# Will this change to a Trainium2 kernel pass its check?

The kernel runs 3 model parts in a row (unet, mamba780, pythia1b) on the 8 cores of one Trainium2 chip. It is written with Tile and Bass and kept as a source tree under src/, which a build step joins into one file. The check builds it, runs it in the instruction-level simulator with the race detector on, and compares the outputs with a reference. The source before the change passes.

## The change

~~~diff
--- a/src/pythia/plan.py
+++ b/src/pythia/plan.py
@@ -17,7 +17,7 @@
     ("upb", (P, UP, TOK), F32), ("hid", (P, UP, TOK), BF), ("eye8", (P, 128), BF)])
 PLAN += pack("MA", 0, [("rv", (P, 8, 2 * TOK), F32), ("po", (P, CHUNKS, TOK), F32), ("ysl", (P, 2, TOK), F32),
                           ("y2s", (TOK, HEAD), BF), ("smx", (TOK, 4), F32)])
-L_K, L_Q, L_V, L_VP, L_UP0, L_UP1, L_PO, L_DN0, L_DN1 = range(MAMBA_LOADS, MAMBA_LOADS + 9)
+L_K, L_Q, L_V, L_UP0, L_UP1, L_VP, L_PO, L_DN0, L_DN1 = range(MAMBA_LOADS, MAMBA_LOADS + 9)
 def _thirds(dst, src, cuts):
     return [(dst[:, a:b], src[:, a:b]) for a, b in zip(cuts, cuts[1:])]
 def _rows(x):
@@ -25,15 +25,16 @@
 def early(k):
     past = k.ins["pythia1b_k_past"].rearrange("b o s e -> s (b o) e")
     return [_thirds(k.sb["kp"], past, (0, 8, 16, 24))]
-def resident(k, names):
-    past = k.ins["pythia1b_v_past"].rearrange("b o s e -> s (b o) e")
-    return [_thirds(k.sb["vp"], past, (0, 8, 16, 24)) if x == "p" else _thirds(k.sb[f"pw{x}"], _rows(k.ins[f"pythia1b_w_{x}"]), (0, 6, 11, 16)) for x in names]
+def attention(k):
+    return [_thirds(k.sb[f"pw{x}"], _rows(k.ins[f"pythia1b_w_{x}"]), (0, 6, 11, 16)) for x in "kqv"]
 def up(k, half):
     cuts = (0, 3, 6, 8) if half == 0 else (8, 11, 14, 16)
     return [_thirds(k.sb["wup"], _rows(k.ins["pythia1b_w_up"]), cuts)]
 def last(k):
+    past = k.ins["pythia1b_v_past"].rearrange("b o s e -> s (b o) e")
     o, dn = _rows(k.ins["pythia1b_w_o"]), _rows(k.ins["pythia1b_w_down"])
     w = k.sb["pwo"]
-    out = [[(w[:, 0], o[:, 0]), (w[:, 1, 0:1024], o[:, 1, 0:1024]), (w[:, 1, 1024:2048], o[:, 1, 1024:2048])]]
+    out = [_thirds(k.sb["vp"], past, (0, 8, 16, 24))]
+    out += [[(w[:, 0], o[:, 0]), (w[:, 1, 0:1024], o[:, 1, 0:1024]), (w[:, 1, 1024:2048], o[:, 1, 1024:2048])]]
     return out + [_thirds(k.sb["wdown"], dn, cuts) for cuts in ((0, 2, 3, 4), (4, 6, 7, 8))]
 
--- a/src/schedule.py
+++ b/src/schedule.py
@@ -50,7 +50,7 @@
     after_gather(k, 4)
     output.own_rows(k, y0)
     stream.issue(k, mamba.L_O, mamba.output_loads(k))
-    stream.issue(k, pythia.L_K, pythia.resident(k, "kqvp"))
+    stream.issue(k, pythia.L_K, pythia.attention(k))
     stream.issue(k, pythia.L_UP0, pythia.up(k, 0))
     stream.issue(k, pythia.L_UP1, pythia.up(k, 1))
 def mamba_layer(k, y0):
@@ -123,7 +123,7 @@
     load_table(k, SQRT)
     k.sp.wait_ge(k.sem("mo.xp"), 1)
     k.sp.wait_ge(k.sem("mg.r24"), 64)
-    stream.issue(k, pythia.L_PO, pythia.last(k))
+    stream.issue(k, pythia.L_VP, pythia.last(k))
     m_output.sum24(k, b[6], b[7])
     rows.partial_pe(k, 0, b[3])
     p_norm.mean(k, b[7])
~~~

## Review

The diff moves the load of tile vp from the resident list issued beside kqv to the later list issued at L_VP, and renumbers L_UP0, L_UP1 and L_VP. This read is to find out where plan.py packs vp and its neighbours and how the load numbers are defined.

~~~text
$ cat -n src/pythia/plan.py | sed -n '1,60p'
1	from src.common.arena import pack
2	from src.common.kernel import BF, F32, P
3	from src.mamba.plan import L_KP, LOADS as MAMBA_LOADS
4	from src.pythia.config import CHUNKS, HEAD, NROWS, OWN, TOK, UP
5	PLAN = pack("PK", 0, [("kT", (P, 2, TOK, 128), BF), ("pwq", (P, CHUNKS, HEAD), BF), ("pwk", (P, CHUNKS, HEAD), BF), ("pwv", (P, CHUNKS, HEAD), BF),
6	                      ("vp", (P, TOK, HEAD), BF)])
7	PLAN += pack("MA", 0, [("kp", (P, TOK, HEAD), BF)])
8	PLAN += pack("UW", 0, [("wup", (P, CHUNKS, 128 * UP), BF)])
9	PLAN += [("wdown", (P, UP, 2048), BF, "MW", 0), ("pwo", (P, 2, 2048), BF, "MW", 32768)]
10	PLAN += pack("SPARE", 3712, [("prow", (NROWS, 128), BF), ("pcol", (P, NROWS), F32), ("rot", (64, 64), BF)])
11	PLAN += pack("UA", 1280, [("y2row", (TOK, 2048), BF)])
12	PLAN += pack("UA", 6400, [
13	    ("xT", (P, CHUNKS, TOK), BF), ("ha", (P, CHUNKS, TOK), BF), ("hm", (P, CHUNKS, TOK), BF), ("pgain", (P, 4, CHUNKS, TOK), BF), ("pt1", (P, CHUNKS, TOK), BF),
14	    ("xf", (P, OWN, TOK), F32), ("xsq", (P, OWN, TOK), BF), ("xh", (P, OWN, TOK), BF), ("rsb", (P, TOK), F32), ("lnm", (P, TOK), F32), ("lnr", (P, TOK), F32),
15	    ("dgs", (TOK, TOK), F32), ("qk", (P, 2, 2, TOK), BF), ("vT", (P, 2, TOK), F32), ("prod", (P, 2, TOK), F32), ("sS", (P, TOK), F32),
16	    ("pe1", (TOK, 130), BF), ("pT", (P, TOK), BF), ("dg2", (TOK, 2, TOK), F32), ("rp", (P, 2, TOK), F32), ("mixT", (P, 2, TOK), BF),
17	    ("upb", (P, UP, TOK), F32), ("hid", (P, UP, TOK), BF), ("eye8", (P, 128), BF)])
18	PLAN += pack("MA", 0, [("rv", (P, 8, 2 * TOK), F32), ("po", (P, CHUNKS, TOK), F32), ("ysl", (P, 2, TOK), F32),
19	                          ("y2s", (TOK, HEAD), BF), ("smx", (TOK, 4), F32)])
20	L_K, L_Q, L_V, L_VP, L_UP0, L_UP1, L_PO, L_DN0, L_DN1 = range(MAMBA_LOADS, MAMBA_LOADS + 9)
21	def _thirds(dst, src, cuts):
22	    return [(dst[:, a:b], src[:, a:b]) for a, b in zip(cuts, cuts[1:])]
23	def _rows(x):
24	    return x.rearrange("(k p) n -> p k n", p=128)
25	def early(k):
26	    past = k.ins["pythia1b_k_past"].rearrange("b o s e -> s (b o) e")
27	    return [_thirds(k.sb["kp"], past, (0, 8, 16, 24))]
28	def resident(k, names):
29	    past = k.ins["pythia1b_v_past"].rearrange("b o s e -> s (b o) e")
30	    return [_thirds(k.sb["vp"], past, (0, 8, 16, 24)) if x == "p" else _thirds(k.sb[f"pw{x}"], _rows(k.ins[f"pythia1b_w_{x}"]), (0, 6, 11, 16)) for x in names]
31	def up(k, half):
32	    cuts = (0, 3, 6, 8) if half == 0 else (8, 11, 14, 16)
33	    return [_thirds(k.sb["wup"], _rows(k.ins["pythia1b_w_up"]), cuts)]
34	def last(k):
35	    o, dn = _rows(k.ins["pythia1b_w_o"]), _rows(k.ins["pythia1b_w_down"])
36	    w = k.sb["pwo"]
37	    out = [[(w[:, 0], o[:, 0]), (w[:, 1, 0:1024], o[:, 1, 0:1024]), (w[:, 1, 1024:2048], o[:, 1, 1024:2048])]]
38	    return out + [_thirds(k.sb["wdown"], dn, cuts) for cuts in ((0, 2, 3, 4), (4, 6, 7, 8))]
~~~

Lines 5 to 6 of src/pythia/plan.py place vp last in pack PK, and line 20 gives the load numbers. This read of the second part of src/schedule.py is to find out what stands around the issue at L_PO.

~~~text
$ cat -n src/schedule.py | sed -n '81,160p'
81	    k.pool.wait_ge(k.sem("mj.pe"), 6)
82	    rows.residual(k)
83	    output.send_rows(k, y0)
84	    rows.repeat(k)
85	    for x in (2, 3, 4):
86	        m_conv.taps(k, x)
87	    load_table(k, SILU)
88	    for x in range(5):
89	        m_conv.activate(k, x)
90	    ssd.link(k, b[7])
91	    proj.gate(k, b[6], 1, "mg.z", 1)
92	    gate.copy_z(k, 1, b[6])
93	    ssd.turn(k)
94	    ssd.values(k)
95	    k.pe.wait_ge(k.sem("mf.ac"), 16)
96	    proj.gate(k, b[6], 0, "mg.z", 2)
97	    gate.copy_z(k, 0, b[6])
98	    gate.silu(k, 2)
99	    k.pe.wait_ge(k.sem("mf.ac"), 18)
100	    ssd.states(k, b[7], b[0])
101	    for c in (1, 0):
102	        gate.silu(k, c)
103	    ssd.inside(k, 2, b[4])
104	    ssd.carried(k, 2, b[7])
105	    gate.gate(k, 2, b[4])
106	    ssd.inside(k, 1, b[5])
107	    ssd.carried_pe(k, 1, b[0])
108	    ssd.inside(k, 0, b[3])
109	    gate.turn(k, 2, b[6])
110	    ssd.carried_dve(k, 1, b[0])
111	    m_output.partial24(k, b[7])
112	    k.pe.wait_ge(k.sem("mg.t"), 2)
113	    k.pe.wait_ge(k.sem("ms.dv"), 13)
114	    m_output.residual_rows(k, b[4], b[6])
115	    m_output.residual_turn(k, b[0])
116	    for c, bank, out in ((1, b[5], b[1]), (0, b[3], b[2])):
117	        gate.gate(k, c, bank)
118	        gate.turn(k, c, out)
119	    rows.squares_send(k)
120	    p_prep.gains(k)
121	def pythia_layer(k):
122	    b = k.ps
123	    load_table(k, SQRT)
124	    k.sp.wait_ge(k.sem("mo.xp"), 1)
125	    k.sp.wait_ge(k.sem("mg.r24"), 64)
126	    stream.issue(k, pythia.L_PO, pythia.last(k))
127	    m_output.sum24(k, b[6], b[7])
128	    rows.partial_pe(k, 0, b[3])
129	    p_norm.mean(k, b[7])
130	    p_norm.variance(k, b[7])
131	    rows.partial_pe(k, 1, b[4])
132	    load_table(k, EXP)
133	    p_norm.affine(k, 0, "ha")
134	    p_norm.affine(k, 1, "hm")
135	    p_output.begin(k)
136	    for i, bank in enumerate((b[7], b[0], b[1])):
137	        p_qkv.project(k, i, bank)
138	    p_qkv.finish(k, (b[7], b[0], b[1]), b[2])
139	    p_attention.scores(k, b[2], b[0])
140	    p_attention.softmax(k, b[0])
141	    ffn.up(k, b[6], range(0, 4))
142	    rows.partial_pe(k, 2, b[5])
143	    k.pe.wait_ge(k.sem("pq.dv"), 4)
144	    p_attention.turn(k, b[1], b[2])
145	    p_attention.mix(k, b[7])
146	    ffn.up(k, b[6], range(4, 8))
147	    load_table(k, GELU)
148	    m_output.squares_scale(k)
149	    rows.partial_send(k, 0, (b[3], b[4], b[5]))
150	    ffn.gelu(k, b[6])
151	    p_output.partial(k, b[0])
152	    p_output.send(k, b[0])
153	    k.sp.wait_ge(k.sem("un.own"), 16)
154	    on_rank0_wait(k, "un.rows", GAIN)
155	def last_rows(k, y1):
156	    b = k.ps
157	    rows.rounded(k, k.pe, 0)
158	    for x in range(3, 9):
159	        rows.partial_pe(k, x, b[x - 2])
160	    rows.partial_send(k, 1, (b[1], b[2], b[3]))
~~~

Line 20 of src/pythia/plan.py defines nine load numbers. This search is to find out which lines of src/ use L_VP, L_UP0, L_UP1, L_PO, L_DN0, L_DN1, L_K, L_Q, L_V, the resident function or the stream module.

~~~text
$ grep -rnE 'L_VP|L_UP|L_PO|L_DN|L_K\b|L_Q\b|L_V\b|resident|stream\.' src
src/pythia/output.py:4:from src.pythia.plan import L_DN0, L_DN1, L_PO
src/pythia/output.py:14:    pe.wait_ge(ring(k, L_PO), TURN * (L_PO // RING + 1))
src/pythia/output.py:19:    for load in (L_DN0, L_DN1):
src/pythia/plan.py:20:L_K, L_Q, L_V, L_VP, L_UP0, L_UP1, L_PO, L_DN0, L_DN1 = range(MAMBA_LOADS, MAMBA_LOADS + 9)
src/pythia/plan.py:28:def resident(k, names):
src/pythia/attention.py:4:from src.pythia.plan import L_VP
src/pythia/attention.py:50:    pe.wait_ge(ring(k, L_VP), TURN * (L_VP // RING + 1))
src/pythia/ffn.py:4:from src.pythia.plan import L_UP0, L_UP1
src/pythia/ffn.py:8:    for load in (L_UP0, L_UP1):
src/pythia/qkv.py:4:from src.pythia.plan import L_K, L_Q, L_V
src/pythia/qkv.py:5:WEIGHTS = (("pwq", L_Q), ("pwk", L_K), ("pwv", L_V))
src/schedule.py:14:    stream.issue(k, 0, weights[0 : unet.L_C2])
src/schedule.py:25:    stream.issue(k, unet.L_C2, weights[unet.L_C2 : unet.L_K])
src/schedule.py:28:    stream.issue(k, unet.L_K, weights[unet.L_K :])
src/schedule.py:33:    stream.issue(k, mamba.L_Z, mamba.loads(k))
src/schedule.py:34:    stream.issue(k, pythia.L_KP, pythia.early(k))
src/schedule.py:52:    stream.issue(k, mamba.L_O, mamba.output_loads(k))
src/schedule.py:53:    stream.issue(k, pythia.L_K, pythia.resident(k, "kqvp"))
src/schedule.py:54:    stream.issue(k, pythia.L_UP0, pythia.up(k, 0))
src/schedule.py:55:    stream.issue(k, pythia.L_UP1, pythia.up(k, 1))
src/schedule.py:126:    stream.issue(k, pythia.L_PO, pythia.last(k))
src/unet/plan.py:57:L_C1, L_C2, L_Q, L_QS, L_K, L_KS, L_V, L_VS, L_O = 0, 3, 6, 7, 8, 9, 10, 11, 12
src/unet/qkv.py:5:from src.unet.plan import L_K, L_KS, L_Q, L_QS, L_V, L_VS
src/unet/qkv.py:11:    loaded(k, L_Q)
src/unet/qkv.py:12:    loaded(k, L_K)
src/unet/qkv.py:33:    loaded(k, L_V)
~~~

Lines 53 to 55 and 126 of src/schedule.py issue the loads, and src/pythia/attention.py line 50 waits for L_VP by a ring semaphore. Hazards to settle: ring counts mixed by two loads in flight, the sp engine blocking, and bytes of vp. This read asks how src/common/stream.py issues and throttles.

~~~text
$ cat -n src/common/stream.py | sed -n '1,60p'
1	RING = 8
2	TURN = 48
3	def ring(k, i):
4	    return k.sem(f"w{i % RING}")
5	def issue(k, first, loads):
6	    for i, parts in enumerate(loads, first):
7	        assert len(parts) == 3
8	        if i >= RING:
9	            k.sp.wait_ge(ring(k, i), TURN * (i // RING))
10	        for dst, src in parts:
11	            k.sp.dma_start(out=dst, in_=src).then_inc(ring(k, i), 16)
~~~

The search listed src/pythia/attention.py line 50 as the wait with L_VP. This read is to find out which engine reads vp, under which waits, and what else on that engine stands ahead.

~~~text
$ cat -n src/pythia/attention.py | sed -n '1,70p'
1	from src.common.kernel import ACT, ALU, AXIS, BF
2	from src.common.stream import RING, TURN, ring
3	from src.pythia.config import PAST, SCALE, TOK
4	from src.pythia.plan import L_VP
5	def scores(k, bank_t, bank):
6	    s, pe, v, ap, dv, qk = k.sb, k.pe, k.dve, k.sem("pa.pe"), k.sem("pa.dv"), k.sb["qk"]
7	    v.wait_ge(k.sem("pq.dv"), 3)
8	    v.scalar_tensor_tensor(s["prod"][:], qk[:, 0], SCALE, qk[:, 1], ALU.mult, ALU.mult).then_inc(dv, 1)
9	    pe.wait_ge(k.sem("pq.dv"), 3)
10	    pe.wait_ge(k.sem("pk.ac"), 6)
11	    for b in range(TOK):
12	        for m in range(2):
13	            mm = pe.matmul(bank_t[:, b : b + 1], s["kT"][:, m, b], qk[:, 0, m, b : b + 1], start=(b + m == 0), stop=(b == TOK - 1 and m == 1), skip_group_check=True)
14	    mm.then_inc(ap, 1)
15	    v.wait_ge(ap, 1)
16	    v.tensor_copy(s["sS"][:], bank_t[:, 0:TOK]).then_inc(dv, 1)
17	    pe.wait_ge(dv, 1)
18	    for m in range(2):
19	        pe.matmul(bank[0:TOK, PAST : PAST + 1], s["prod"][:, m], s["ones_f"][:, 0:1], start=(m == 0), stop=(m == 1))
20	    pe.wait_ge(dv, 2)
21	    pe.transpose(bank[0:TOK, 0:PAST], s["sS"][:], s["eye"][:]).then_inc(ap, 1)
22	def softmax(k, bank):
23	    s, v, a, ap, dv, mx = k.sb, k.dve, k.act, k.sem("pa.pe"), k.sem("pa.dv"), k.sb["smx"]
24	    v.wait_ge(ap, 2)
25	    v.tensor_reduce(mx[:, 0:1], bank[0:TOK, 0 : PAST + 1], AXIS.X, ALU.max, negate=True).then_inc(dv, 1)
26	    a.wait_ge(dv, 3)
27	    a.activation(s["pe1"][:, 0 : PAST + 1], bank[0:TOK, 0 : PAST + 1], ACT.Exp, bias=mx[:, 0:1], accum_out=mx[:, 1:2]).then_inc(k.sem("pa.ac"), 1)
28	    v.wait_ge(k.sem("pa.ac"), 1)
29	    v.reciprocal(mx[:, 2:3], mx[:, 1:2]).then_inc(dv, 1)
30	    v.wait_ge(dv, 4)
31	    eye = s["eye"][0:TOK, 0:TOK]
32	    v.tensor_scalar(s["dg2"][:, 0], eye, mx[:, 2:3], None, ALU.mult).then_inc(dv, 1)
33	    v.scalar_tensor_tensor(s["dg2"][:, 1], eye, mx[:, 2:3], s["pe1"][:, PAST : PAST + 1].to_broadcast([TOK, TOK]), ALU.mult, ALU.mult).then_inc(dv, 1)
34	def turn(k, bank_p, bank_d):
35	    s, pe, v, ap, dv = k.sb, k.pe, k.dve, k.sem("pa.pe"), k.sem("pa.dv")
36	    pe.wait_ge(k.sem("pa.ac"), 1)
37	    pe.transpose(bank_p[:].bitcast(BF)[:, 0:TOK], s["pe1"][:, 0:PAST], s["eye_bf"][0:TOK, 0:TOK]).then_inc(ap, 1)
38	    v.wait_ge(ap, 3)
39	    v.tensor_copy(s["pT"][:], bank_p[:].bitcast(BF)[:, 0:TOK]).then_inc(dv, 1)
40	    pe.wait_ge(dv, 6)
41	    pe.matmul(bank_d[:, 0 : 2 * TOK], s["ones_f"][0:TOK, :], s["dg2"][:].rearrange("p i t -> p (i t)")).then_inc(ap, 1)
42	    v.wait_ge(ap, 4)
43	    v.tensor_copy(s["rp"][:].rearrange("p i t -> p (i t)"), bank_d[:, 0 : 2 * TOK]).then_inc(dv, 1)
44	    v.wait_ge(dv, 8)
45	    v.wait_ge(k.sem("pq.dv"), 4)
46	    v.tensor_tensor(s["vT"][:], s["vT"][:], s["rp"][:, 1].unsqueeze(1).to_broadcast([128, 2, TOK]), ALU.mult).then_inc(dv, 1)
47	def mix(k, bank):
48	    s, pe, v, ap, dv = k.sb, k.pe, k.dve, k.sem("pa.pe"), k.sem("pa.dv")
49	    pe.wait_ge(dv, 7)
50	    pe.wait_ge(ring(k, L_VP), TURN * (L_VP // RING + 1))
51	    for m in range(2):
52	        for b in range(TOK):
53	            mm = pe.matmul(bank[:, TOK * m + b : TOK * m + b + 1], s["vp"][:, b, 128 * m : 128 * m + 128], s["pT"][:, b : b + 1],
54	                           start=(m + b == 0), stop=(m * b == TOK - 1), skip_group_check=True)
55	    mm.then_inc(ap, 1)
56	    v.wait_ge(ap, 5)
57	    v.wait_ge(dv, 9)
58	    src = bank[:, 0 : 2 * TOK].rearrange("p (m t) -> p m t", m=2)
59	    v.tensor_tensor(s["prod"][:], src, s["rp"][:, 0].unsqueeze(1).to_broadcast([128, 2, TOK]), ALU.mult).then_inc(dv, 1)
60	    v.wait_ge(dv, 10)
61	    v.tensor_tensor(s["mixT"][:], s["prod"][:], s["vT"][:], ALU.add).then_inc(dv, 1)
~~~

Line 3 of src/pythia/plan.py takes MAMBA_LOADS from src/mamba/plan.py, whose lines were not yet shown. This read is to find out the value of LOADS and of L_KP and where the mamba tiles lie.

~~~text
$ cat -n src/mamba/plan.py | sed -n '1,60p'
1	from concourse import bass
2	from src.common.arena import pack
3	from src.common.kernel import BF, F32, P
4	from src.mamba.config import BC, CH, CHUNKS, DT, DT_END, EXTRA, LAST, MINE, ROWS, U, WIDTH, Z
5	from src.unet.plan import LOADS as UNET_LOADS
6	KC = CHUNKS + EXTRA
7	PLAN = pack("CONST", 4096, [("tri", (P, 128), F32), ("ones_f", (P, 128), F32), ("mask4", (P, 512), BF), ("mask_f", (P, 512), F32)])
8	PLAN += pack("MW", 0, [("win", (P, KC, WIDTH), BF)])
9	PLAN += pack("CONST", 1632, [("tri_bf", (P, 128), BF), ("dah", (P, 18), BF), ("dal", (P, 18), BF), ("gT24", (P, 3, 32), BF)])
10	PLAN += pack("MO", 0, [("wor", (P, 3, CH), BF)])
11	PLAN += pack("UG", 0, [("rx", (ROWS, 3, CH), BF), ("r24", (96, 2, CH), BF), ("link", (P, 384), BF), ("put2", (P, 2, 128), BF), ("pb", (P, 2, CH), BF),
12	                       ("ssg24", (LAST, 8), F32), ("ssg", (P, 8, 3), F32)])
13	PLAN += pack("UG", 9216, [("yb", (P, 3, 512), BF)])
14	PLAN += pack("UG", 15360, [("p24", (96, 512), BF)])
15	PLAN += pack("MA", 7680, [("rb", (P, 3, CH), BF)])
16	PLAN += pack("UA", 6400, [
17	    ("E", (P, 18, 128), BF), ("vald", (P, 3, MINE), BF), ("vald2", (P, 2, MINE), BF), ("S1", (P, MINE), BF), ("S2", (P, MINE), BF),
18	    ("ysum", (P, 2, MINE), F32)])
19	PLAN += pack("UA", 19456, [("wcol", (P, 10), BF), ("pick", (P, 80), BF)])
20	PLAN += pack("UA", 2560, [("xrow", (LAST, CH), BF), ("xres", (P, 12, LAST), BF)])
21	PLAN += pack("MA", 0, [("sq", (P, CHUNKS, 384), BF)])
22	PLAN += pack("MA", 0, [("sz", (P, 3, MINE), BF), ("mg", (P, 3, MINE), BF), ("gT", (P, 3, 384), BF), ("sqj", (P, MINE), BF)])
23	PLAN += pack("MA", 7680, [("Rb", (P, 384), F32), ("uS", (P, 5, 392), BF), ("valT", (P, 3, 384), BF), ("putT", (P, 384), BF), ("getT", (P, 384), BF)])
24	PLAN += pack("MA", 16992, [
25	    ("dg", (P, 20, 128), BF), ("dskip", (P, 3, 128), BF), ("mvrow", (17, 128), BF), ("trow", (4, 640), BF), ("brow3", (1, 18), BF),
26	    ("gcol", (P, 17), F32), ("tapc", (P, 20), F32), ("b18", (P, 18), F32), ("skc", (P, 3), F32), ("rst", (P, 3), F32),
27	    ("dx", (P, 18), F32), ("dl", (P, 18), F32), ("dt", (P, 18), F32), ("da", (P, 18), F32), ("na", (P, 6), F32), ("nrl", (P, 18), F32),
28	    ("tot", (P, 18), F32), ("er", (P, 18), F32), ("de", (P, 18), F32), ("et", (P, 18), F32), ("ssq", (P, 3), F32),
29	    ("rs", (P, 3), F32), ("rs24", (24, 1), F32), ("pickx", (P, 80), F32)])
30	PLAN += pack("UG", 12288, [("pb2", (P, CH), BF)])
31	FIRST = UNET_LOADS
32	L_Z, L_ZX, L_U, L_UX, L_BC, L_BCX, L_KP, L_O = range(FIRST, FIRST + 8)
33	LOADS = FIRST + 8
34	def _rows(dst, src):
35	    by = src.rearrange("(r q) n -> r q n", q=160)
36	    return [(dst[:, 0:8], src.rearrange("(r q) n -> q r n", q=160)[0:128])] + [(dst[:, 8 + h], by[:, 128 + h : 160 : 2]) for h in range(2)]
37	def _extra(dst, src):
38	    last = src[1408:1440].rearrange("(c h) n -> c h n", h=2)
39	    return [(dst[:, 10], src[1280:1408]), (dst[0:96, 11], src[1440:1536]), (dst[0:16, 12:14], last)]
40	def loads(k):
41	    win, w = k.sb["win"], {x: k.ins[f"mamba780_w_{x}"] for x in "zu"}
42	    mine = w["u"][:, bass.ds(k.rank(k.sp) * MINE, MINE)]
43	    out = []
44	    for at, n, src in ((Z, MINE, w["z"]), (U, MINE, mine), (BC, 256, w["u"][:, 3072:3328])):
45	        out += [_rows(win[:, :, at : at + n], src[0:1280]), _extra(win[:, :, at : at + n], src)]
46	    return out
47	def dt_loads(k):
48	    dst, src = k.sb["win"][:, :, DT:DT_END], k.ins["mamba780_w_dt"]
49	    for out, in_ in _rows(dst, src[0:1280]) + _extra(dst, src):
50	        k.pool.dma_start(out=out, in_=in_).then_inc(k.sem("w.dt"), 16)
51	def output_loads(k):
52	    by = k.ins["mamba780_w_o"].rearrange("(m p) n -> p m n", p=128)
53	    return [[(k.sb["wor"][:, m], by[:, m]) for m in range(3)]]
54	def vectors(k):
55	    s, ins = k.sb, {x: k.ins[f"mamba780_{x}"] for x in ("g_a", "taps", "dt_bias", "a_log", "skip", "g_o")}
56	    g, r = ins["g_a"], s["mvrow"]
57	    by = g[0:1280].rearrange("(r q) -> r q", q=160)
58	    out = [(r[0:8, :], by[:, 0:128], False)]
59	    out += [(r[8 + h : 9 + h, :].rearrange("o (r c) -> o r c", r=8), by[:, 128 + h : 160 : 2].unsqueeze(0), True) for h in range(2)]
60	    out += [(r[10:11, :], g[1280:1408].unsqueeze(0), False), (r[11:12, 0:96], g[1440:1536].unsqueeze(0), False)]
~~~

Line 1 of src/pythia/plan.py imports pack from src/common/arena.py. This read is to find out how regions such as PK, MA, UW and MW are placed and whether tiles that share bytes are ordered by the arena.

~~~text
$ cat -n src/common/arena.py | sed -n '1,60p'
1	from contextlib import contextmanager
2	from src.common.kernel import BF, F32, P
3	BASE, END = 16512, 229344
4	SIZES = dict(CONST=8192, UW=33280, UG=23040, UA=19968, MO=9216, PK=49152, MA=27648, MW=29568, YT=7680, SPARE=4960)
5	START, _at = {}, BASE
6	for _name, _size in SIZES.items():
7	    START[_name] = _at
8	    _at += _size
9	assert _at <= END, _at
10	def pack(region, byte, tensors):
11	    rows = []
12	    for name, shape, dtype in tensors:
13	        size = 2 if dtype == BF else 4
14	        for n in shape[1:]:
15	            size *= n
16	        rows.append((name, shape, dtype, region, byte))
17	        byte += (size + 31) // 32 * 32
18	    assert byte <= SIZES[region], (region, name, byte)
19	    return rows
20	def place(k, plan):
21	    for name, shape, dtype, region, byte in plan:
22	        k.sb[name] = k.nc.alloc_sbuf_tensor_at(name, list(shape), dtype, offset=START[region] + byte)
23	def banks(k):
24	    for i in range(8):
25	        k.ps[i] = k.nc.alloc_psum_tensor(f"bank{i}", [P, 512], F32)
26	@contextmanager
27	def section(k, name, dram=(), engines=("pe", "act", "dve", "pool", "sp")):
28	    k.sb.touched, k.ps.touched, done = frozenset(), frozenset(), {}
29	    with k.tc.tile_critical(name=name, done=done):
30	        yield
31	        tiles = [t[:] for t in (*(k.sb[n] for n in sorted(k.sb.touched)), *(k.ps[i] for i in sorted(k.ps.touched)), *dram)]
32	        for e in engines:
33	            fin = k.sem(f"{name}.{e}")
34	            getattr(k, e).nop().then_inc(fin, 1)
35	            done[(fin, 1)] = tiles
~~~

src/common/stream.py lines 8 to 11 make sp wait for load i minus 8 before load i; lines 47 to 50 of src/pythia/attention.py put the wait for vp on pe ahead of output.partial. Open: a cycle through mo.xp or mg.r24. Who increments and waits for these?

~~~text
$ grep -rnE 'mo\.xp|mg\.r24|k\.sp\b|\bsp\.|ring\(|loaded\(|"w[0-9{]|f"w' src
src/mamba/output.py:11:    mm.then_inc(k.sem("mo.xp"), 1)
src/mamba/output.py:13:    a.wait_ge(k.sem("mo.xp"), 1)
src/mamba/output.py:25:    mm.then_inc(k.sem("mo.xp"), 1)
src/mamba/output.py:26:    a.wait_ge(k.sem("mo.xp"), 2)
src/mamba/output.py:37:    pe.wait_ge(ring(k, L_O), TURN * (L_O // RING + 1))
src/mamba/output.py:46:    how = dict(remote_sem=k.sem("mg.r24"), local_sem=k.sem("mg.l"))
src/mamba/output.py:58:    pe.wait_ge(k.sem("mg.r24"), 64)
src/mamba/output.py:64:    v.wait_ge(k.sem("mg.r24"), 64)
src/mamba/rows.py:58:    k.sp.wait_ge(k.sem("mr.y"), j + 1)
src/mamba/rows.py:60:        k.sp.dma_start(out=dst, in_=src).then_inc(k.sem("mo.own"), 16)
src/mamba/plan.py:42:    mine = w["u"][:, bass.ds(k.rank(k.sp) * MINE, MINE)]
src/mamba/prep.py:61:        v.wait_ge(ring(k, i), TURN * (i // RING + 1))
src/pythia/output.py:14:    pe.wait_ge(ring(k, L_PO), TURN * (L_PO // RING + 1))
src/pythia/output.py:20:        pe.wait_ge(ring(k, load), TURN * (load // RING + 1))
src/pythia/attention.py:50:    pe.wait_ge(ring(k, L_VP), TURN * (L_VP // RING + 1))
src/pythia/ffn.py:9:        pe.wait_ge(ring(k, load), TURN * (load // RING + 1))
src/pythia/qkv.py:10:    pe.wait_ge(ring(k, load), TURN * (load // RING + 1))
src/pythia/prep.py:32:    pe.wait_ge(ring(k, L_KP), TURN * (L_KP // RING + 1))
src/schedule.py:10:    k.sp.wait_ge(arrival(k, n, "B"), 16 * (n // 2 + 1))
src/schedule.py:124:    k.sp.wait_ge(k.sem("mo.xp"), 1)
src/schedule.py:125:    k.sp.wait_ge(k.sem("mg.r24"), 64)
src/schedule.py:153:    k.sp.wait_ge(k.sem("un.own"), 16)
src/schedule.py:171:    k.sp.wait_ge(k.sem("mo.own"), 16 * 9)
src/schedule.py:179:    with k.tc.If(k.rank(k.sp) == 0):
src/common/stream.py:3:def ring(k, i):
src/common/stream.py:4:    return k.sem(f"w{i % RING}")
src/common/stream.py:9:            k.sp.wait_ge(ring(k, i), TURN * (i // RING))
src/common/stream.py:11:            k.sp.dma_start(out=dst, in_=src).then_inc(ring(k, i), 16)
src/unet/output.py:9:    k.pe.wait_ge(ring(k, L_O), TURN * (L_O // RING + 1))
src/unet/output.py:31:    k.sp.wait_ge(k.sem("un.y"), 4)
src/unet/output.py:32:    k.sp.dma_start(out=rows_view(dram)[:, :, 0:MINE], in_=k.sb["xt"][:]).then_inc(k.sem("un.own"), 16)
src/unet/plan.py:64:    odd = k.rank(k.sp) % 2
src/unet/plan.py:65:    out = [_rows(s[f"w{c}"][:, :, j], w[c][j]) for c in ("c1", "c2") for j in range(3)]
src/unet/plan.py:67:        out.append(_rows(s[f"w{x}"][:, :, 0:128], w[x][:, bass.ds(odd * 192, 128)]))
src/unet/plan.py:68:        out.append(_rows(s[f"w{x}"][:, :, 128:192], w[x][:, 128:192]))
src/unet/conv.py:13:            pe.wait_ge(ring(k, i), TURN * (i // RING + 1))
src/unet/load.py:12:    k.sp.dma_start(out=s["xt"][:], in_=ins["unet_x"].rearrange("(i p) c -> p i c", p=128)).then_inc(ld, 16)
src/unet/load.py:13:    k.sp.dma_start(out=s["groups_f"][:], in_=table[:, 128:640]).then_inc(k.sem("in.g"), 16)
src/unet/qkv.py:7:def loaded(k, i):
src/unet/qkv.py:8:    k.pe.wait_ge(ring(k, i), TURN * (i // RING + 1))
(46 lines in all)
~~~

Line 4 of src/common/arena.py fixes the region sizes and pack adds offsets with no overlap test between plans. Open: other tenants of PK. Which lines of src/ place tiles there, and which lines name vp?

~~~text
$ grep -rnE '"PK"|"UW"|"MW"|\["vp"\]|"wup"|"pwo"|"wdown"|section\(|tile_critical' src
src/mamba/plan.py:8:PLAN += pack("MW", 0, [("win", (P, KC, WIDTH), BF)])
src/pythia/output.py:18:            pe.matmul(bank[:, TOK * o : TOK * o + TOK], s["pwo"][:, m, 128 * o : 128 * o + 128], s["mixT"][:, m], start=False, stop=False, skip_group_check=True)
src/pythia/output.py:24:            mm = pe.matmul(bank[:, TOK * o : TOK * o + TOK], s["wdown"][:, j, 128 * o : 128 * o + 128], s["hid"][:, j], start=False,
src/pythia/plan.py:5:PLAN = pack("PK", 0, [("kT", (P, 2, TOK, 128), BF), ("pwq", (P, CHUNKS, HEAD), BF), ("pwk", (P, CHUNKS, HEAD), BF), ("pwv", (P, CHUNKS, HEAD), BF),
src/pythia/plan.py:8:PLAN += pack("UW", 0, [("wup", (P, CHUNKS, 128 * UP), BF)])
src/pythia/plan.py:9:PLAN += [("wdown", (P, UP, 2048), BF, "MW", 0), ("pwo", (P, 2, 2048), BF, "MW", 32768)]
src/pythia/plan.py:30:    return [_thirds(k.sb["vp"], past, (0, 8, 16, 24)) if x == "p" else _thirds(k.sb[f"pw{x}"], _rows(k.ins[f"pythia1b_w_{x}"]), (0, 6, 11, 16)) for x in names]
src/pythia/plan.py:33:    return [_thirds(k.sb["wup"], _rows(k.ins["pythia1b_w_up"]), cuts)]
src/pythia/plan.py:36:    w = k.sb["pwo"]
src/pythia/plan.py:38:    return out + [_thirds(k.sb["wdown"], dn, cuts) for cuts in ((0, 2, 3, 4), (4, 6, 7, 8))]
src/pythia/attention.py:53:            mm = pe.matmul(bank[:, TOK * m + b : TOK * m + b + 1], s["vp"][:, b, 128 * m : 128 * m + 128], s["pT"][:, b : b + 1],
src/pythia/ffn.py:12:            mm = pe.matmul(bank[:, TOK * j : TOK * j + TOK], s["wup"][:, ch, 128 * j : 128 * j + 128], s["hm"][:, ch], start=(ch == 0), stop=(ch == 15))
src/schedule.py:188:    with arena.section(k, "unet"):
src/schedule.py:190:    with arena.section(k, "mamba", [y0]):
src/schedule.py:195:    with arena.section(k, "rows", [y1]):
src/common/arena.py:27:def section(k, name, dram=(), engines=("pe", "act", "dve", "pool", "sp")):
src/common/arena.py:29:    with k.tc.tile_critical(name=name, done=done):
src/unet/plan.py:10:    ("wc1", (P, CHUNKS, 3, MINE), BF, "UW", 0),
src/unet/plan.py:11:    ("wc2", (P, CHUNKS, 3, MINE), BF, "UW", 9600),
src/unet/plan.py:12:    ("wq", (P, CHUNKS, 192), BF, "UW", 19200),
src/unet/plan.py:13:    ("wk", (P, CHUNKS, 192), BF, "UW", 23040),
src/unet/plan.py:14:    ("wv", (P, CHUNKS, MINE), BF, "UW", 26880),
src/unet/plan.py:15:    ("wo", (P, CHUNKS, MINE), BF, "UW", 30080),
~~~

The search listed src/unet/plan.py line 57 with the unet load numbers. This read is to find out LOADS, which fixes the ring of each later load, and the placement of the unet tiles.

~~~text
$ cat -n src/unet/plan.py | sed -n '1,80p'
1	from concourse import bass
2	from src.common.kernel import BF, F32, P
3	from src.unet.config import CHUNKS, MINE, PITCH
4	PLAN = [
5	    ("eye", (P, 128), F32, "CONST", 0),
6	    ("groups", (P, 512), BF, "CONST", 512),
7	    ("groups_f", (P, 512), F32, "UA", 14944),
8	    ("eye_bf", (P, 128), BF, "CONST", 2560),
9	    ("ones_bf", (P, 128), BF, "CONST", 2816),
10	    ("wc1", (P, CHUNKS, 3, MINE), BF, "UW", 0),
11	    ("wc2", (P, CHUNKS, 3, MINE), BF, "UW", 9600),
12	    ("wq", (P, CHUNKS, 192), BF, "UW", 19200),
13	    ("wk", (P, CHUNKS, 192), BF, "UW", 23040),
14	    ("wv", (P, CHUNKS, MINE), BF, "UW", 26880),
15	    ("wo", (P, CHUNKS, MINE), BF, "UW", 30080),
16	    ("gA", (P, CHUNKS, PITCH), BF, "UG", 0),
17	    ("gB", (P, CHUNKS, PITCH), BF, "UG", 11520),
18	    ("xt", (P, 4, MINE), BF, "UA", 0),
19	    ("x0", (P, 512), BF, "UA", 1280),
20	    ("x1", (P, 128), BF, "UA", 2304),
21	    ("xn0", (P, 512), F32, "UA", 2560),
22	    ("xn1", (P, 128), F32, "UA", 4608),
23	    ("h0", (P, 512), BF, "UA", 5120),
24	    ("h1", (P, 128), BF, "UA", 6144),
25	    ("vrow", (16, MINE), BF, "UA", 6400),
26	    ("vrow4", (16, 128), BF, "UA", 6720),
27	    ("vec", (P, 11, 2), F32, "UA", 6976),
28	    ("gn_st", (P, 12), F32, "UA", 7072),
29	    ("gn_mv", (P, 4), F32, "UA", 7136),
30	    ("gn_gm", (P, 4), F32, "UA", 7168),
31	    ("gn_hi", (P, 4), BF, "CONST", 1536),
32	    ("gn_lo", (P, 4), BF, "CONST", 1568),
33	    ("gn_ms", (P, 2), F32, "CONST", 1600),
34	    ("gn_sc", (P, 2), F32, "UA", 7200),
35	    ("gn_bi", (P, 2), F32, "UA", 7232),
36	    ("brow", (4, 128), BF, "UA", 7264),
37	    ("brv", (1, MINE), BF, "UA", 7520),
38	    ("bcol", (P, 4), F32, "UA", 7840),
39	    ("bvb", (P, MINE), F32, "UA", 7872),
40	    ("q0", (P, 512), BF, "UA", 8512),
41	    ("k0", (P, 512), BF, "UA", 9536),
42	    ("qs", (P, 256), BF, "UA", 10560),
43	    ("ks", (P, 512), BF, "UA", 11072),
44	    ("v0", (P, 4, MINE), BF, "UA", 12096),
45	    ("negm", (P, 3, 4), BF, "UA", 13376),
46	    ("mrow", (P, 512), BF, "UA", 13408),
47	    ("mrowc", (P, 256), BF, "UA", 14432),
48	    ("rec0", (P, 512), F32, "UA", 14944),
49	    ("rec1", (P, 128), F32, "UA", 16992),
50	    ("inv64", (P, 128), BF, "CONST", 3072),
51	    ("warm", (P, 512), BF, "MA", 26496),
52	    ("neghalf", (P, 128), F32, "CONST", 3456),
53	    ("pt", (P, 2, 4, 512), BF, "UG", 0),
54	    ("ptc", (P, 4, 512), BF, "MA", 12288),
55	    ("yT", (P, CHUNKS, 384), BF, "YT", 0),
56	]
57	L_C1, L_C2, L_Q, L_QS, L_K, L_KS, L_V, L_VS, L_O = 0, 3, 6, 7, 8, 9, 10, 11, 12
58	LOADS = 13
59	def _rows(dst, src):
60	    by = src.rearrange("(r q) n -> r q n", q=160)
61	    return [(dst[:, 0:8], src.rearrange("(r q) n -> q r n", q=160)[0:128])] + [(dst[:, 8 + h], by[:, 128 + h : 160 : 2]) for h in range(2)]
62	def loads(k):
63	    s, w = k.sb, {x: k.ins[f"unet_w_{x}"] for x in ("c1", "c2", "q", "k", "v", "o")}
64	    odd = k.rank(k.sp) % 2
65	    out = [_rows(s[f"w{c}"][:, :, j], w[c][j]) for c in ("c1", "c2") for j in range(3)]
66	    for x in "qk":
67	        out.append(_rows(s[f"w{x}"][:, :, 0:128], w[x][:, bass.ds(odd * 192, 128)]))
68	        out.append(_rows(s[f"w{x}"][:, :, 128:192], w[x][:, 128:192]))
69	    out.append(_rows(s["wv"][:, :, 0:128], w["v"][:, bass.ds(odd * 192, 128)]))
70	    out.append(_rows(s["wv"][:, :, 128:160], w["v"][:, bass.ds(odd * 32 + 128, 32)]))
71	    by = w["o"].rearrange("(k q) n -> q k n", q=320)
72	    last = w["o"].rearrange("(k q) n -> k q n", q=320)[:, 128:192].rearrange("k (x h) n -> k x (h n)", h=2)
73	    wo = s["wo"]
74	    out.append([(wo[:, 0:8:2], by[0:128]), (wo[:, 1:8:2], by[192:320]), (wo[:, 8:10].rearrange("p h n -> p (h n)"), last)])
75	    assert len(out) == LOADS
76	    return out
~~~

The grep put increments of mo.xp at lines 11 and 25 and the mg.r24 waits at lines 58 and 64 of src/mamba/output.py. This read is to find out the engine and the function of each, and whether any stands behind the vp wait on pe.

~~~text
$ cat -n src/mamba/output.py | sed -n '1,80p'
1	from src.common.kernel import ACT, ALU, AXIS, BF
2	from src.common.stream import RING, TURN, ring
3	from src.mamba.config import EPS, INNER, LAST
4	from src.mamba.plan import L_O
5	def residual_rows(k, bank_a, bank_b):
6	    s, pe, a = k.sb, k.pe, k.act
7	    wide, fold, eye, x = bank_a[:].bitcast(BF), bank_b[:].bitcast(BF), s["eye_bf"], s["xrow"]
8	    for ch in range(10):
9	        dst = wide[0:LAST, 128 * ch : 128 * ch + 128] if ch < 8 else fold[0:LAST, 128 * (ch - 8) : 128 * (ch - 7)]
10	        mm = pe.transpose(dst, s["yT"][:, ch, 384 - LAST : 384], eye[:])
11	    mm.then_inc(k.sem("mo.xp"), 1)
12	    by = x[:, 0:1280].rearrange("p (r q) -> p r q", q=160)
13	    a.wait_ge(k.sem("mo.xp"), 1)
14	    a.copy(by[:, :, 0:128], wide[0:LAST, 0:1024].rearrange("p (r q) -> p r q", q=128))
15	    for h in range(2):
16	        a.copy(by[:, :, 128 + h : 160 : 2], fold[0:LAST, 128 * h : 128 * h + 128].rearrange("p (r c) -> p r c", r=8)).then_inc(k.sem("mo.x"), 1)
17	    a.wait_ge(k.sem("mo.x"), 2)
18	    a.copy(x[:, 1280:1536], x[:, 0:256]).then_inc(k.sem("mo.x"), 1)
19	def residual_turn(k, bank):
20	    s, pe, a, eye, x = k.sb, k.pe, k.act, k.sb["eye_bf"], k.sb["xrow"]
21	    turned = bank[:].bitcast(BF)[:, 0 : 12 * LAST]
22	    pe.wait_ge(k.sem("mo.x"), 3)
23	    for ch in range(12):
24	        mm = pe.transpose(turned[:, LAST * ch : LAST * ch + LAST], x[:, 128 * ch : 128 * ch + 128], eye[0:LAST, 0:LAST])
25	    mm.then_inc(k.sem("mo.xp"), 1)
26	    a.wait_ge(k.sem("mo.xp"), 2)
27	    a.copy(s["xres"][:].rearrange("p c t -> p (c t)"), turned).then_inc(k.sem("mo.x"), 1)
28	def scale(k, out, sums, dv, value, pool):
29	    v = k.dve
30	    v.tensor_reduce(out, sums, AXIS.X, ALU.add).then_inc(dv, 1)
31	    v.wait_ge(dv, value - 1)
32	    v.tensor_scalar(out, out, 1.0 / INNER, EPS, ALU.mult, ALU.add).then_inc(dv, 1)
33	    k.pool.wait_ge(dv, value)
34	    k.pool.tensor_tensor(out, out, k.sb["neghalf"][0 : out.shape[0], 0 : out.shape[1]], ALU.pow).then_inc(pool, 1)
35	def partial24(k, bank):
36	    s, pe, a, p = k.sb, k.pe, k.act, k.pool
37	    pe.wait_ge(ring(k, L_O), TURN * (L_O // RING + 1))
38	    pe.wait_ge(k.sem("mg.t"), 1)
39	    for m in range(3):
40	        for n in range(3):
41	            mm = pe.matmul(bank[32 * n : 32 * n + 32, :], s["gT24"][:, m], s["wor"][:, m, 512 * n : 512 * n + 512], start=(m == 0), stop=(m == 2),
42	                           tile_position=(0, 32 * n))
43	    mm.then_inc(k.sem("mo.pe24"), 1)
44	    a.wait_ge(k.sem("mo.pe24"), 1)
45	    a.copy(s["p24"][:], bank[0:96, :]).then_inc(k.sem("mo.p24"), 1)
46	    how = dict(remote_sem=k.sem("mg.r24"), local_sem=k.sem("mg.l"))
47	    p.wait_ge(k.sem("mg.sq"), 1)
48	    p.remote_dma_broadcast_einops(s["ssg24"][:].unsqueeze(2), s["ssq"][128 - LAST : 128, 2:3], repeat="R p i -> S p R i", **how)
49	    p.wait_ge(k.sem("mo.p24"), 1)
50	    for n in range(3):
51	        dst = s["r24"][:, :, 512 * n : 512 * n + 512]
52	        p.remote_dma_broadcast_einops(dst, s["p24"][32 * n : 32 * n + LAST, :], repeat="R (h a) c -> S (R a) h c", sizes={"h": 2}, **how)
53	def squares_scale(k):
54	    k.dve.wait_ge(k.sem("mr.s"), 16)
55	    scale(k, k.sb["rs"][:], k.sb["ssg"][:].rearrange("p r i -> p i r"), k.sem("mr.dv"), 2, k.sem("mr.pool"))
56	def sum24(k, bank, bank_s):
57	    s, pe, v, dv = k.sb, k.pe, k.dve, k.sem("mo.dv24")
58	    pe.wait_ge(k.sem("mg.r24"), 64)
59	    for ch in range(12):
60	        for h in range(2):
61	            mm = pe.matmul(bank[:, LAST * ch : LAST * ch + LAST], s["r24"][:, h, 128 * ch : 128 * ch + 128], s["pick"][0:96, 32 + 24 * h : 56 + 24 * h],
62	                           start=(h == 0), stop=(h == 1))
63	    mm.then_inc(k.sem("mo.pe24"), 1)
64	    v.wait_ge(k.sem("mg.r24"), 64)
65	    v.tensor_reduce(s["rs24"][:], s["ssg24"][:], AXIS.X, ALU.add).then_inc(dv, 1)
66	    v.wait_ge(dv, 1)
67	    v.tensor_scalar(s["dgs"][:], s["eye"][0:LAST, 0:LAST], s["rs24"][:], None, ALU.mult).then_inc(dv, 1)
68	    pe.wait_ge(dv, 2)
69	    pe.matmul(bank_s[:, 0:LAST], s["ones_f"][0:LAST, :], s["dgs"][:]).then_inc(k.sem("mo.pe24"), 1)
70	    v.wait_ge(k.sem("mo.pe24"), 3)
71	    v.tensor_scalar(s["rsb"][:], bank_s[:, 0:LAST], 1.0 / INNER, EPS, ALU.mult, ALU.add).then_inc(dv, 1)
72	    k.act.wait_ge(dv, 3)
73	    k.act.activation(s["rsb"][:], s["rsb"][:], ACT.Sqrt).then_inc(k.sem("mo.rs"), 1)
74	    v.wait_ge(k.sem("mo.rs"), 1)
75	    v.reciprocal(s["rsb"][:], s["rsb"][:]).then_inc(dv, 1)
76	    v.wait_ge(dv, 4)
77	    y = bank[:, 0 : 12 * LAST].rearrange("p (c t) -> p c t", t=LAST)
78	    v.tensor_tensor(s["xf"][:], y, s["rsb"][:].unsqueeze(1).to_broadcast([128, 12, LAST]), ALU.mult).then_inc(dv, 1)
79	    v.wait_ge(dv, 5)
80	    v.wait_ge(k.sem("mo.x"), 4)
~~~

Pack in src/common/arena.py sums the shapes, but TOK, HEAD, CHUNKS and UP were not shown. Open: the bytes of vp in PK. What values does src/pythia/config.py give them?

~~~text
$ grep -rnE = src/pythia/config.py
1:TOK, CH, PAST, HEAD, FF = 24, 2048, 128, 256, 8192
2:CHUNKS = CH // 128
3:OWN = 12
4:UP = FF // 8 // 128
5:ROT = 32
6:EPS = 1e-5
7:SCALE = 0.0625
8:EIGHT = ("core_a", "core_b", "hbm")
9:SHARD = {f"pythia1b_{x}": (None, EIGHT) for x in ("w_q", "w_k", "w_v", "w_up")}
10:SHARD |= {f"pythia1b_{x}": (EIGHT, None) for x in ("w_o", "w_down")}
11:SHARD |= {f"pythia1b_{x}": (EIGHT,) for x in ("b_q", "b_k", "b_v", "b_o", "b_up", "b_down")}
12:SHARD |= {f"pythia1b_{x}": (None, EIGHT, None, None) for x in ("k_past", "v_past")}
13:ROWS = (("g_a", 16), ("b_a", 16), ("g_m", 16), ("b_m", 16), ("b_q", 2), ("b_k", 2), ("b_up", 8), ("b_o", 2), ("b_down", 2), ("b_v", 2))
14:G_A, B_A, G_M, B_M, B_Q, B_K, B_UP, B_O, B_DOWN, B_V, COS, SIN = 0, 16, 32, 48, 64, 66, 68, 76, 78, 80, 82, 83
15:NROWS = 84
~~~

Line 9 of src/common/stream.py shows the ring wait on sp. The config gives TOK 24, HEAD 256, CHUNKS 16. Does the changed kernel pass the check?

## Verdict

1. The change renumbers the loads. UNET LOADS is 13 and mamba adds 8, so K, Q, V are 21 to 23; UP0 goes from 25 to 24, UP1 from 26 to 25, VP from 24 to 26. PO, DN0, DN1 stay 27 to 29. last returns four loads from L_VP on, in matching order.
2. Ring counts: stream.py line 9 makes sp wait 48*(i//8). UP0 waits for load 16, UP1 for 17, VP for 18, each issued earlier on sp. Readers wait 48*4 = 192 through the same constants (ffn.py 8-9, attention.py 50), so no other load meets the count.
3. Bytes: vp starts at 12288 + 3*8192 = 36864 in PK and ends at 49152, the region's size; the grep shows PK in src/pythia/plan.py alone. A later write meets no other tenant.
4. Loads 13 to 18 still finish before wdown overwrites win.
5. Deadlock, the heaviest risk: pe waits for vp in mix, sp issues it after mo.xp 1 and mg.r24 64. pe raises mo.xp in residual_rows and itself waits mg.r24 64 in sum24, both before mix. No cycle.
6. It passes.

Forecast: passes.

## The check

~~~text
tile_stack_unet_mamba780_pythia1b.py: 37 modules, 1810 lines
Relative error of output 0 in the simulator: 2.764e-03
Relative error of output 1 in the simulator: 4.701e-03
Relative error of output 2 in the simulator: 5.452e-03
1 passed
~~~

## What the pass rests on

The check passed with all three outputs compared, which answers the question with yes and does not show why. The renumbered wait for L_VP at line 50 of src/pythia/attention.py is the wait between the sp load of vp and its pe reads. Does the kernel fail once that line alone is gone?

The wait at line 50 of src/pythia/attention.py holds pe until load 26 has brought ring w2 to 192. The change issues vp on sp only after mo.xp and mg.r24. The other waits of pe ahead of mix are for other loads, for compute or for other transfers, as that for mg.r24 in sum24, which the remote broadcasts of partial24 raise; the ring waits for DN0 and DN1 come later. Without it the matmul on vp has no order with the DMA writes of load 26, and the race detector should name that pair.

~~~diff
--- a/src/pythia/attention.py
+++ b/src/pythia/attention.py
@@ -47,7 +47,6 @@
 def mix(k, bank):
     s, pe, v, ap, dv = k.sb, k.pe, k.dve, k.sem("pa.pe"), k.sem("pa.dv")
     pe.wait_ge(dv, 7)
-    pe.wait_ge(ring(k, L_VP), TURN * (L_VP // RING + 1))
     for m in range(2):
         for b in range(TOK):
             mm = pe.matmul(bank[:, TOK * m + b : TOK * m + b + 1], s["vp"][:, b, 128 * m : 128 * m + 128], s["pT"][:, b : b + 1],
~~~

A data race: the run likely stops with RaceCondition between the sp DMA write of vp and the pe matmul in mix. An uninitialized read of vp is the less likely message.

~~~text
tile_stack_unet_mamba780_pythia1b.py: 37 modules, 1809 lines
E   concourse.bass_interp.WorkerRaceCondition: Worker process crashed during simulation: 1 (exit code 1), 2 (exit code 1), 3 (exit code 1), 4 (exit code 1), 5 (exit code 1), 6 (exit code 1), 7 (exit code 1), 8 (exit code 1)
E   Worker 1 raised bass_rust.RaceCondition: Single-core race (core 0)
E   READ(timed_kernel/vp_214) without proper synchronization with prior op WRITE(timed_kernel/vp_214) that updates w2 to 160, but this READ only waited on w2 >= 144. The prior op is SDMA packets on HWDGE queue of SP (qSPDynamicHW) engines 0,1,2,3,4,5,6,7,8,9,10,11,12,13,14,15 (#81 on engine 0).
E   Prior Instruction I-2502 :  SP DMACopy wait:S[w2]>=144 out=[dt.bfloat16@timed_kernel/vp_214_set:[[6144, 128], [256, 8], [1, 256]]] in=[dt.bfloat16@pythia1b_v_past_set:[[256, 128], [32768, 8], [1, 256]]] queue=qSPDynamicHW mode=Copy oob_is_err=True cce_op=AluOpType.bypass single_packet=False ant_dge_precooked=True  update:S[w2]+=16 layer=timed_kernel
E   Current Instruction I-2899 :  PE Matmult wait:S[pa_dv]>=7 out=[dt.float32@bank7_set:[[512, 128], [1, 1]]] in=[dt.bfloat16@timed_kernel/pT_240_set:[[24, 128], [1, 1]], dt.bfloat16@timed_kernel/vp_214_set:[[6144, 128], [1, 128]]] start_tensor_calc=True stop_tensor_calc=False tile_size=(128, 128) tile_position=(0, 0)  layer=timed_kernel
E   Prior WRITE AP: PhysicalAccessPattern(ap=[[6144, 128], [256, 8], [1, 256]], offset=0, dtype=dt.bfloat16, dynamic_ap_info=None, memref='timed_kernel/vp_214', memsetref='timed_kernel/vp_214_set', shape_register=None, bass_ap=None)
E   Current READ AP: PhysicalAccessPattern(ap=[[6144, 128], [1, 128]], offset=0, dtype=dt.bfloat16, dynamic_ap_info=None, memref='timed_kernel/vp_214', memsetref='timed_kernel/vp_214_set', shape_register=None, bass_ap=None)
E   Shadow view of prior WRITE:1879
E   Shadow view of current READ:2278
E   Prior Instruction Traceback:
E     File "test_sim_stack_unet_mamba780_pythia1b.py", line 1161, in test_tile_stack_unet_mamba780_pythia1b
E       _rtest()
E     File "test_sim_stack_unet_mamba780_pythia1b.py", line 867, in test_tile_stack_unet_mamba780_pythia1b
E       _ret = tile_stack_unet_mamba780_pythia1b_kernel(tc, ins, outs)
E     File "src/main.py:9, in tile_stack_unet_mamba780_pythia1b_kernel
E       schedule__run(common_kernel__Kernel(tc, ins, outs))
E     File "src/schedule.py:193, in schedule__run
E       schedule__pythia_layer(k)
E     File "src/schedule.py:126, in schedule__pythia_layer
E       common_stream__issue(k, pythia_plan__L_VP, pythia_plan__last(k))
E     File "src/common/stream.py:11, in common_stream__issue
E       k.sp.dma_start(out=dst, in_=src).then_inc(common_stream__ring(k, i), 16)
E   Current Instruction Traceback:
E     File "test_sim_stack_unet_mamba780_pythia1b.py", line 1161, in test_tile_stack_unet_mamba780_pythia1b
E       _rtest()
E     File "test_sim_stack_unet_mamba780_pythia1b.py", line 867, in test_tile_stack_unet_mamba780_pythia1b
E       _ret = tile_stack_unet_mamba780_pythia1b_kernel(tc, ins, outs)
E     File "src/main.py:9, in tile_stack_unet_mamba780_pythia1b_kernel
E       schedule__run(common_kernel__Kernel(tc, ins, outs))
E     File "src/schedule.py:193, in schedule__run
E       schedule__pythia_layer(k)
E     File "src/schedule.py:145, in schedule__pythia_layer
E       pythia_attention__mix(k, b[7])
E     File "src/pythia/attention.py:52, in pythia_attention__mix
E       mm = pe.matmul(bank[:, pythia_config__TOK * m + b : pythia_config__TOK * m + b + 1], s["vp"][:, b, 128 * m : 128 * m + 128], s["pT"][:, b : b + 1],
E   caused by RuntimeError: in instruction I-2899: OpDebugInfo(OpDebugInfoData { op_name: None, tensorizer_id: None, filename: Some("tile_stack_unet_mamba780_pythia1b.py"), lineno: Some(926), bass_funcname: Some("pythia_attention__mix"), kernel_name: Some("test_tile_stack_unet_mamba780_pythia1b:timed_kernel"), 
E   (The other workers' errors are in this exception's `raised`, and on stderr.)
1 failed
~~~

## Why

The load of tile vp and its reader still meet on one count. In the changed src/pythia/plan.py L_VP is load 26, on semaphore w2; src/schedule.py issues it on sp behind mo.xp and mg.r24, and mix in src/pythia/attention.py makes pe wait for w2 at 192, computed from the same L_VP. The changed kernel passed. With that wait alone removed, worker 1 raised RaceCondition: a matmul in mix read vp having waited only for w2 at 144, while the DMA named raises it to 160. The runs do not isolate the freedom from a cycle; by the source, pe raises mo.xp and waits for mg.r24 at 64 before mix. In these runs, the reads of vp held with a wait for the load's full ring count ahead of them, and one raced without it.

Read before the verdict: src/pythia/plan.py:1-60, src/schedule.py:81-160, src/common/stream.py:1-60, src/pythia/attention.py:1-70, src/mamba/plan.py:1-60, src/common/arena.py:1-60, src/unet/plan.py:1-80, src/mamba/output.py:1-80.
